# Will this change to a Trainium2 kernel pass its check?

The kernel runs 3 model parts in a row (mamba780, stable3, mt5d) on the 8 cores of one Trainium2 chip. It is written with Tile and Bass and kept as a source tree under src/, which a build step joins into one file. The check builds it, runs it in the instruction-level simulator with the race detector on, and compares the outputs with a reference. The source before the change passes.

## The change

~~~diff
--- a/src/common/stream.py
+++ b/src/common/stream.py
@@ -4,6 +4,7 @@
         self.tc, self.nc = tc, tc.nc
         self.ring = [tc.alloc_semaphore(f"load{i}") for i in range(DEPTH)]
         self.counts, self.issued, self.done = [0] * DEPTH, 0, None
+        self.gentle = False
     def enter(self, done):
         self.counts, self.done = [0] * DEPTH, done
     def load(self, tensor, out, source):
@@ -11,6 +12,9 @@
         sem = self.ring[slot]
         if self.counts[slot]:
             self.nc.sync.wait_ge(sem, self.counts[slot])
+        before = (self.issued - 1) % DEPTH
+        if self.gentle and self.counts[before]:
+            self.nc.sync.wait_ge(self.ring[before], self.counts[before])
         self.nc.sync.dma_start(out=out, in_=source).then_inc(sem, 16)
         self.issued += 1
         self.counts[slot] += 16
--- a/src/schedule.py
+++ b/src/schedule.py
@@ -28,10 +28,9 @@
         at.pid = nc.sync.partition_id()
         at.late = g.stream.vectors("m_late", nc.sync, m_load.late(m, ins, at.pid))
         m_load.weights(g, m, ins, at, at.pid)
-        s_load.cache(g, s.k[:1], ins["stable3_k_past"])
+        s_load.cache(g, s.k, ins["stable3_k_past"], range(1))
         g.stream.vectors("s_vectors", nc.sync, s_load.vectors(s, ins))
-        s_load.cache(g, s.k, ins["stable3_k_past"], 1)
-        s_load.projections(g, s, ins)
+        s_load.cache(g, s.k, ins["stable3_k_past"], range(1, 7))
         switch(g, LOG_EXP)
         at.ready = consts.build(g)
         at.cleared = links.clear(g, m)
@@ -54,56 +53,64 @@
         switch(g, LOG_EXP)
     x.deal(m.every[:].bitcast(INT32), m.mine[:].bitcast(INT32), "R p S c -> S p R c")
     with g.section("turn a"):
-        turns.turn("ADADADADADAD")
+        turns.turn("ADADADADA")
     with g.section("mamba out"):
         finish.finish(g, m, at)
     x.gather(m.y0[:], m.y[:], "R p c -> S p R c")
     nc.gpsimd.dma_start(out=by_core(outs[0][:, :]), in_=m.y0[:])
     with g.section("turn b"):
-        turns.turn("ADADADADADADAD")
+        turns.turn("DADADADA")
 def stable(g, m, s, t, at, x, ins, outs, turns):
     nc = g.nc
     with g.section("attention"):
         own = s_load.residual(g, s, m.y0, nc.gpsimd.partition_id())
         s_norm.stats(g, s, at, m.y0)
-        turns.turn("D")
+        nc.sync.wait_ge(g.dve.sem, at.arrived)
+        weights = s_load.projections(g, s, ins)
+        turns.tickets = dict(enumerate(s_load.cache(g, s.k, ins["stable3_k_past"], range(7, 12)), 7))
         s_norm.norm(g, s, at, m.y0)
-        turns.turn("ADA")
-        project.project(g, s, at, range(0, 5))
-        v_loads = s_load.cache(g, s.v[:4], ins["stable3_v_past"])
+        project.project(g, s, at, range(0, 5), weights)
+        v_loads = s_load.cache(g, s.v, ins["stable3_v_past"], range(8))
         nc.sync.wait_ge(*own)
         nc.sync.wait_ge(g.pe.sem, at.h_read)
-        v_loads += s_load.cache(g, s.v, ins["stable3_v_past"], 4)
+        v_loads += s_load.cache(g, s.v, ins["stable3_v_past"], range(8, 11))
         s_load.head_weights(g, s, ins, at.pid)
-        s_load.rest_weights(g, s, ins, at.pid)
+        v_loads += s_load.cache(g, s.v, ins["stable3_v_past"], range(11, 12))
+        g.stream.gentle = True
         for names, tiles in ((("w_q", "w_k", "w_v"), (t.wq, t.wk, t.wv)), (("w_ck", "w_cv", "w_cq"), (t.wck, t.wcv, t.wcq))):
             t_load.heads(g, ins, at.pid, names, tiles)
+        s_load.rest_weights(g, s, ins, at.pid)
         values.clear(g, s, at)
         project.turn(g, s, at, 0)
         queries.queries(g, s, at)
         project.turn(g, s, at, 1)
         project.product(g, s, at)
         softmax.new_scores(g, s, at)
-        scored = []
-        for n in range(sc.THIRDS):
-            if n == 2:
-                scores.rows(g, s, at, 0, scored[0])
-            scores.scores(g, s, at, turns, n)
-            scored.append(at.scored)
+        scores.scores(g, s, at, turns, 0)
+        first = at.scored
+        turns.turn("A")
+        scores.rows(g, s, at, 0, first)
+        softmax.powers(g, s, at, 0)
+        turns.turn("DA")
+        scores.scores(g, s, at, turns, 1)
+        second = at.scored
+        softmax.weights(g, s, at, 0)
+        turns.turn("A")
+        scores.rows(g, s, at, 1, second)
+        softmax.powers(g, s, at, 1)
+        turns.turn("AADA")
+        softmax.weights(g, s, at, 1)
+        turns.turn("DADAD")
+        scores.scores(g, s, at, turns, 2)
+        scores.rows(g, s, at, 2, at.scored)
+        softmax.powers(g, s, at, 2)
+        softmax.weights(g, s, at, 2)
         nc.sync.wait_ge(g.pe.sem, at.scored)
         t_load.rows(g, ins, "mem", t.mem)
         t_load.out_weights(g, ins, "w_o", t.wo)
         t_load.out_weights(g, ins, "w_co", t.wco)
         for name, tile in (("w_gate", t.wg), ("w_up", t.wu), ("w_down", t.wd)):
             t_load.rows(g, ins, name, tile)
-        softmax.powers(g, s, at, 0)
-        scores.rows(g, s, at, 1, scored[1])
-        softmax.weights(g, s, at, 0)
-        softmax.powers(g, s, at, 1)
-        scores.rows(g, s, at, 2, scored[2])
-        softmax.weights(g, s, at, 1)
-        softmax.powers(g, s, at, 2)
-        softmax.weights(g, s, at, 2)
         for n in range(sc.THIRDS):
             values.values(g, s, at, v_loads, n)
         values.new_weights(g, s, at)
@@ -114,24 +121,28 @@
         prepare.prepare(g, t)
         src.turn("ADADAD")
     with g.section("head out"):
-        out.out(g, s, s.y_head, s.x_head, s.wo_head, 2, slice(0, sc.HEAD_OUT))
+        span = slice(0, sc.HEAD_OUT)
+        out.add(g, s.y_head, s.x_head, 2, span, out.multiply(g, s, s.wo_head, 2, span))
     x.gather(t.x[:], s.y_head[:], "R p c -> S p R c")
-    with g.section("source keys"):
-        for half in range(2):
-            src.keys(half)
-        src.values()
-def decoder(g, s, t, at, x, ins, outs):
+    with g.section("rest out"):
+        for bank, span in ((4, slice(0, sc.MID_OUT)), (5, slice(sc.MID_OUT, sc.REST_OUT))):
+            out.add(g, s.y_rest, s.x_rest, bank, span, out.multiply(g, s, s.wo_rest, bank, span))
+    return src
+def decoder(g, s, t, at, x, ins, outs, src):
     nc = g.nc
     every1, every2 = (e[:].rearrange("p (r t) -> p r t", r=8) for e in (t.every1, t.every2))
     with g.section("own attention"):
         t_norm.norm(g, t, at, t.x, 0)
         own_attention.projections(g, t, at)
         own_attention.scores(g, t, at)
-        out.out(g, s, s.y_rest, s.x_rest, s.wo_rest, 1, slice(0, sc.MID_OUT))
+        src.keys(0)
         own_attention.mix(g, t, at)
+    x.gather(t.rests[:], s.y_rest[:], "R p c -> S p R c")
     x.gather(every1, t.mix[:], "R p t -> S p R t")
-    with g.section("clock a"):
-        warm(g, 7, 13)
+    with g.section("source keys"):
+        src.keys(1)
+        src.values()
+        warm(g, 5, 2)
     with g.section("cross attention"):
         halves = add_out.add_out(g, t, at, t.every1, t.wo, t.x, t.x1)
         t_norm.norm(g, t, at, t.x1, 1, halves)
@@ -139,13 +150,11 @@
         t_norm.spread(g, t, at)
         t_norm.queries(g, t, at, q, 3)
         cross_attention.scores(g, t, at)
-        out.out(g, s, s.y_rest, s.x_rest, s.wo_rest, 2, slice(sc.MID_OUT, sc.REST_OUT))
         cross_attention.softmax(g, t, at)
         cross_attention.mix(g, t, at)
     x.gather(every2, t.cmix[:], "R p t -> S p R t")
     with g.section("clock b"):
         warm(g, 7, 13)
-    x.gather(t.rests[:], s.y_rest[:], "R p c -> S p R c")
     with g.section("forward"):
         halves = add_out.add_out(g, t, at, t.every2, t.wco, t.x1, t.x2)
         for half in halves:
@@ -171,6 +180,6 @@
     t.gains = [g.vectors.add(ins["mt5d_" + name]) for name in ("g_a", "g_c", "g_m")]
     turns = keys.Keys(g, s)
     mamba(g, m, s, t, at, x, ins, outs, turns)
-    stable(g, m, s, t, at, x, ins, outs, turns)
-    decoder(g, s, t, at, x, ins, outs)
+    src = stable(g, m, s, t, at, x, ins, outs, turns)
+    decoder(g, s, t, at, x, ins, outs, src)
 
--- a/src/stable3/keys.py
+++ b/src/stable3/keys.py
@@ -4,6 +4,7 @@
 class Keys:
     def __init__(self, g, p):
         self.g, self.p, self.count, self.free, self.turned, self.open = g, p, 0, [None, None], {}, None
+        self.tickets = {}
     def turn(self, engines, warm_bank=None):
         g = self.g
         nc, pe, act, dve = g.nc, g.pe, g.act, g.dve
@@ -13,6 +14,9 @@
         for letter in engines:
             tile, at = self.p.k[self.count // c.TURNS], self.count % c.TURNS
             flat = tile[:, 1024 * at:1024 * at + 1024]
+            for load in {0: (2 * (self.count // c.TURNS),), 2: (2 * (self.count // c.TURNS) + 1,)}.get(at, ()):
+                if load in self.tickets:
+                    nc.tensor.wait_ge(*self.tickets[load])
             side = self.count % 2
             ps = g.arena.bank(6 + side, BF16)
             if self.free[side]:
--- a/src/stable3/load.py
+++ b/src/stable3/load.py
@@ -16,9 +16,9 @@
             rows = ins["stable3_" + name].rearrange("(p k) c -> p k c", k=c.KT)[:, c.GROUP * i:c.GROUP * (i + 1), :]
             tickets[i].append(g.stream.load(tile, tile[:, j], rows))
     return tickets
-def cache(g, tiles, source, start=0):
+def cache(g, tiles, source, loads=range(2 * c.PAIRS // c.IN_TILE)):
     tickets = []
-    for first in range(c.IN_TILE * start, c.IN_TILE * len(tiles), c.IN_LOAD):
+    for first in (c.IN_LOAD * i for i in loads):
         tile, at = tiles[first // c.IN_TILE][:].rearrange("p (m x) -> p m x", x=c.ROW), first % c.IN_TILE
         rows = source[2 * first:2 * (first + c.IN_LOAD)].rearrange("(m q) h (hi lo) e -> (q h hi) m (lo e)", q=2, lo=c.LOW)
         tickets.append(g.stream.load(tiles[first // c.IN_TILE], tile[:, at:at + c.IN_LOAD, :], rows))
--- a/src/stable3/out.py
+++ b/src/stable3/out.py
@@ -1,13 +1,15 @@
 from concourse import mybir
 from src.stable3 import config as c
 Alu = mybir.AluOpType
-def out(g, p, y, x, weights, bank, cols):
-    nc, pe, dve = g.nc, g.pe, g.dve
+def multiply(g, p, weights, bank, cols):
     ps = g.arena.bank(bank)[:, :cols.stop - cols.start]
     for i in range(32):
-        last = nc.tensor.matmul(ps, p.every[:, c.B * i:c.B * i + 128], weights[:, i, cols], start=i == 0, stop=i == 31)
-    done = pe.up(last)
-    nc.vector.wait_ge(pe.sem, done)
-    dve.up(nc.vector.tensor_tensor(y[:, cols], ps[:c.B], x[:, cols], Alu.add))
-    g.finished(p.every, weights, y, x, g.arena.pairs[bank // 2])
+        last = g.nc.tensor.matmul(ps, p.every[:, c.B * i:c.B * i + 128], weights[:, i, cols], start=i == 0, stop=i == 31)
+    done = g.pe.up(last)
+    g.finished(p.every, weights, g.arena.pairs[bank // 2])
+    return done
+def add(g, y, x, bank, cols, done):
+    g.nc.vector.wait_ge(g.pe.sem, done)
+    g.dve.up(g.nc.vector.tensor_tensor(y[:, cols], g.arena.bank(bank)[:c.B, :cols.stop - cols.start], x[:, cols], Alu.add))
+    g.finished(y, x, g.arena.pairs[bank // 2])
 
--- a/src/stable3/project.py
+++ b/src/stable3/project.py
@@ -1,12 +1,15 @@
 from concourse import mybir
 from src.stable3 import config as c
 Act, Alu, Axis = mybir.ActivationFunctionType, mybir.AluOpType, mybir.AxisListType
-def project(g, p, at, groups):
+def project(g, p, at, groups, tickets):
     nc, pe, act, dve = g.nc, g.pe, g.act, g.dve
     if 0 in groups:
         nc.tensor.wait_ge(dve.sem, at.ht_dve)
         nc.tensor.wait_ge(act.sem, at.ht_act)
     for kt in range(c.GROUP * groups.start, c.GROUP * groups.stop):
+        if kt % c.GROUP == 0:
+            for ticket in tickets[kt // c.GROUP]:
+                nc.tensor.wait_ge(*ticket)
         tile = p.w[kt // c.GROUP]
         for i in range(3):
             last = nc.tensor.matmul(g.arena.bank(2 + i)[:c.B, :c.OWN], p.ht[:, kt, :], tile[:, i, kt % c.GROUP, :],
~~~

## Review

The diff reorders key transposes, scores and softmax in src/schedule.py, moves loads of the key cache, and adds waits. The first question, from the hunk of src/schedule.py, is what order of sections, loads and waits the old schedule has around these places.

~~~text
$ cat -n src/schedule.py | sed -n '1,80p'
1	from types import SimpleNamespace
2	from concourse import mybir
3	import concourse.bass as bass
4	from src.common import consts
5	from src.common.clock import warm
6	from src.common.tables import EXP_TANH, LOG_EXP, switch
7	from src.mamba780 import conv, decay, finish, gate, links, mix
8	from src.mamba780 import load as m_load
9	from src.mamba780 import norm as m_norm
10	from src.mt5d import add_out, cross_attention, forward, own_attention, prepare, source
11	from src.mt5d import load as t_load
12	from src.mt5d import norm as t_norm
13	from src.stable3 import config as sc
14	from src.stable3 import keys, masks, out, project, queries, scores, softmax, values
15	from src.stable3 import load as s_load
16	from src.stable3 import norm as s_norm
17	Engine = mybir.EngineType
18	ORDERED = {Engine.PE, Engine.Activation, Engine.DVE, Engine.Pool}
19	INT32 = mybir.dt.int32
20	def by_core(columns):
21	    return columns.rearrange("t (r c) -> t r c", r=8)
22	def mamba(g, m, s, t, at, x, ins, outs, turns):
23	    nc = g.nc
24	    with g.section("mamba in"):
25	        at.x = g.stream.vectors("m_x", nc.scalar, [(m.x, m.x[:], ins["mamba780_x"][:, :])])
26	        at.early = g.stream.vectors("m_early", nc.scalar, m_load.early(m, ins))
27	        at.rows = g.stream.vectors("rows", nc.scalar, g.vectors.loads)
28	        at.pid = nc.sync.partition_id()
29	        at.late = g.stream.vectors("m_late", nc.sync, m_load.late(m, ins, at.pid))
30	        m_load.weights(g, m, ins, at, at.pid)
31	        s_load.cache(g, s.k[:1], ins["stable3_k_past"])
32	        g.stream.vectors("s_vectors", nc.sync, s_load.vectors(s, ins))
33	        s_load.cache(g, s.k, ins["stable3_k_past"], 1)
34	        s_load.projections(g, s, ins)
35	        switch(g, LOG_EXP)
36	        at.ready = consts.build(g)
37	        at.cleared = links.clear(g, m)
38	        masks.masks(g, s, at)
39	        conv.diagonals(g, m, at, range(3, 5), at.early, 7)
40	        m_norm.norm(g, m, at)
41	        decay.steps(g, m, at)
42	        switch(g, EXP_TANH)
43	        conv.diagonals(g, m, at, range(0, 3), at.late, 6)
44	        at.pair = conv.conv(g, m, at, m.w_pair, at.w_pair, (3, 2), (4, 5))
45	        decay.fade(g, m, at)
46	        at.vectors = g.vectors.turn(g, at.rows, 7)
47	        gate.gate(g, m, at)
48	        links.links(g, m, at)
49	        conv.skips(g, m, at)
50	        at.val = conv.conv(g, m, at, m.w_val, at.w_val, (0, 3), (6, 7))
51	        links.weighted(g, m, at)
52	        mix.mix(g, m, at)
53	        mix.parts(g, m, at)
54	        switch(g, LOG_EXP)
55	    x.deal(m.every[:].bitcast(INT32), m.mine[:].bitcast(INT32), "R p S c -> S p R c")
56	    with g.section("turn a"):
57	        turns.turn("ADADADADADAD")
58	    with g.section("mamba out"):
59	        finish.finish(g, m, at)
60	    x.gather(m.y0[:], m.y[:], "R p c -> S p R c")
61	    nc.gpsimd.dma_start(out=by_core(outs[0][:, :]), in_=m.y0[:])
62	    with g.section("turn b"):
63	        turns.turn("ADADADADADADAD")
64	def stable(g, m, s, t, at, x, ins, outs, turns):
65	    nc = g.nc
66	    with g.section("attention"):
67	        own = s_load.residual(g, s, m.y0, nc.gpsimd.partition_id())
68	        s_norm.stats(g, s, at, m.y0)
69	        turns.turn("D")
70	        s_norm.norm(g, s, at, m.y0)
71	        turns.turn("ADA")
72	        project.project(g, s, at, range(0, 5))
73	        v_loads = s_load.cache(g, s.v[:4], ins["stable3_v_past"])
74	        nc.sync.wait_ge(*own)
75	        nc.sync.wait_ge(g.pe.sem, at.h_read)
76	        v_loads += s_load.cache(g, s.v, ins["stable3_v_past"], 4)
77	        s_load.head_weights(g, s, ins, at.pid)
78	        s_load.rest_weights(g, s, ins, at.pid)
79	        for names, tiles in ((("w_q", "w_k", "w_v"), (t.wq, t.wk, t.wv)), (("w_ck", "w_cv", "w_cq"), (t.wck, t.wcv, t.wcq))):
80	            t_load.heads(g, ins, at.pid, names, tiles)
~~~

The old order is printed: 12 turns in turn a, 14 in turn b, then D and ADA. The hunk calls turns.turn with other counts and scores between them. From the hunk of keys.py, what does turn count, and which state does it leave for scores?

~~~text
$ cat -n src/stable3/keys.py | sed -n '1,60p'
1	from src.common.arena import BF16
2	from src.common.clock import warm
3	from src.stable3 import config as c
4	class Keys:
5	    def __init__(self, g, p):
6	        self.g, self.p, self.count, self.free, self.turned, self.open = g, p, 0, [None, None], {}, None
7	    def turn(self, engines, warm_bank=None):
8	        g = self.g
9	        nc, pe, act, dve = g.nc, g.pe, g.act, g.dve
10	        if self.open is not g.open:
11	            self.open, self.free, self.turned = g.open, [None, None], {}
12	        start = self.count // c.TURNS
13	        for letter in engines:
14	            tile, at = self.p.k[self.count // c.TURNS], self.count % c.TURNS
15	            flat = tile[:, 1024 * at:1024 * at + 1024]
16	            side = self.count % 2
17	            ps = g.arena.bank(6 + side, BF16)
18	            if self.free[side]:
19	                nc.tensor.wait_ge(*self.free[side])
20	            for i in range(8):
21	                last = nc.tensor.transpose(ps[:, 128 * i:128 * i + 128], flat[:, 128 * i:128 * i + 128], g.consts.ident[:])
22	            done = pe.up(last)
23	            if warm_bank is not None:
24	                warm(g, warm_bank, 2)
25	            count, engine, copy = (act, nc.scalar, nc.scalar.copy) if letter == "A" else (dve, nc.vector, nc.vector.tensor_copy)
26	            engine.wait_ge(pe.sem, done)
27	            self.free[side] = self.turned[letter] = count.sem, count.up(copy(flat, ps))
28	            self.count += 1
29	        g.finished(g.consts.ident, g.arena.pairs[3], *self.p.k[start:-(-self.count // c.TURNS)])
~~~

From the hunk of schedule.py, scores.scores receives turns and now runs while turns are interleaved. Which keys does each third need, which banks does it write, and does it call turn itself?

~~~text
$ cat -n src/stable3/scores.py | sed -n '1,60p'
1	from src.stable3 import config as c
2	def scores(g, p, at, keys, n):
3	    nc, pe, dve = g.nc, g.pe, g.dve
4	    banks = g.arena.pairs[(1, 0, 1)[n]]
5	    for ready in [*at.qb, *keys.turned.values()]:
6	        nc.tensor.wait_ge(*ready)
7	    if n == 1:
8	        nc.tensor.wait_ge(g.act.sem, at.new)
9	    elif n == 2:
10	        nc.tensor.wait_ge(dve.sem, at.st[0])
11	    for i in range(c.IN_THIRD):
12	        pair = c.IN_THIRD * n + i
13	        tile, done = p.k[pair // c.IN_TILE], 0
14	        for j, (first, shifts) in enumerate(c.CUTS):
15	            count, chunk, col = len(shifts), 128 * (5 * (pair % c.IN_TILE) + j), 64 * i + 8 * first
16	            last = nc.tensor.matmul(banks[:, col:col + 8 * count], tile[:, chunk:chunk + 128], p.qb[:, done:done + count, pair, :],
17	                                    start=(i % 8, j) == (0, 0), stop=(i % 8, j) == (7, 4), skip_group_check=True)
18	            done += count
19	    at.scored = pe.up(last)
20	    g.finished(p.qb, *p.k[2 * n:2 * n + 2], banks)
21	def rows(g, p, at, n, scored):
22	    nc, pe, dve = g.nc, g.pe, g.dve
23	    banks = g.arena.pairs[(1, 0, 1)[n]]
24	    nc.vector.wait_ge(pe.sem, scored)
25	    for quarter in range(4):
26	        quad = slice(32 * quarter, 32 * quarter + 32)
27	        src = banks[quad, :].rearrange("p (i s x l) -> p x s i l", s=c.LOW, x=4, l=2)[:, quarter]
28	        at.st[n] = dve.up(nc.vector.transpose(p.st[quad, n, :], src))
29	    g.finished(p.st, banks)
~~~

In keys.py, lines 10 and 11 reset turned solely inside turn, and scores.py line 5 waits on keys.turned. The new attention section calls no turns.turn before the first scores call. Where are sections, finished, stream.enter and semaphore clears defined, so it can be seen whether counts from an earlier section still hold?

~~~text
$ grep -rnE 'def section|def finished|\.enter\(|\.open\b|sem_clear|clear_sem|\.turned|def up|class |\.done\b|^[A-Z_, ]+ = ' src
src/main.py:12:CORES = ("core_a", "core_b", "hbm")
src/stable3/queries.py:6:    nc.tensor.wait_ge(dve.sem, at.turned)
src/stable3/config.py:1:B = 96
src/stable3/config.py:2:PAIRS = B // 2
src/stable3/config.py:3:D = 2560
src/stable3/config.py:4:INNER, REPEAT = 1536, 1024
src/stable3/config.py:5:KT = D // 128
src/stable3/config.py:6:GROUP = 4
src/stable3/config.py:7:HEADS = 4
src/stable3/config.py:8:HEAD = 80
src/stable3/config.py:9:ROT = 10
src/stable3/config.py:10:LOW = 8
src/stable3/config.py:11:ROW = HEAD * LOW
src/stable3/config.py:12:OWN = HEADS * HEAD
src/stable3/config.py:13:EPS = 1e-6
src/stable3/config.py:14:SCALE = 0.111803399
src/stable3/config.py:15:HEAD_OUT, MID_OUT, TAIL_OUT = 96, 96, 128
src/stable3/config.py:16:REST_OUT = MID_OUT + TAIL_OUT
src/stable3/config.py:17:THIRDS, IN_THIRD = 3, 16
src/stable3/config.py:18:SPAN = 32 * LOW
src/stable3/config.py:19:HIDE = -1e30
src/stable3/config.py:20:IN_TILE = 8
src/stable3/config.py:21:IN_LOAD = 4
src/stable3/config.py:22:TURNS = IN_TILE * ROW // 1024
src/stable3/config.py:23:CUTS = []
src/stable3/project.py:29:    at.turned = dve.up(nc.vector.tensor_tensor(out[:, :, :2 * c.ROT], p.straight[:, i], p.swap[:, i].rearrange("p h s r -> p h (s r)"), Alu.add))
src/stable3/project.py:35:    nc.vector.wait_ge(dve.sem, at.turned)
src/stable3/plan.py:3:class Plan:
src/stable3/scores.py:5:    for ready in [*at.qb, *keys.turned.values()]:
src/stable3/keys.py:4:class Keys:
src/stable3/keys.py:6:        self.g, self.p, self.count, self.free, self.turned, self.open = g, p, 0, [None, None], {}, None
src/stable3/keys.py:10:        if self.open is not g.open:
src/stable3/keys.py:11:            self.open, self.free, self.turned = g.open, [None, None], {}
src/stable3/keys.py:27:            self.free[side] = self.turned[letter] = count.sem, count.up(copy(flat, ps))
src/mamba780/config.py:1:D = 1536
src/mamba780/config.py:2:KT = D // 128
src/mamba780/config.py:3:OWN = 3072 // 8
src/mamba780/config.py:4:INNER = 3072
src/mamba780/config.py:5:TILES = OWN // 128
src/mamba780/config.py:6:HEADS = 6
(101 lines in all)
~~~

config.py gives TURNS as 8*640/1024 = 5, so six k tiles need 30 turns, but the output was cut before the section code. From the files of src/common, which lines hold section, finished, up, open and the clears, with the DEPTH of the stream?

~~~text
$ grep -rnE 'def |clear|self\.open|DEPTH|reset|wait_ge' src/common
src/common/clock.py:3:def warm(g, bank, count):
src/common/section.py:2:    def __init__(self, tc, name):
src/common/section.py:4:    def up(self, instruction):
src/common/section.py:9:    def __init__(self, tc, arena, consts, vectors, stream):
src/common/section.py:12:        self.open = None
src/common/section.py:13:    def section(self, name):
src/common/section.py:15:    def finished(self, *tensors):
src/common/section.py:18:                self.open.done.setdefault((count.sem, count.n), []).extend(t[:] for t in tensors)
src/common/section.py:20:    def __init__(self, program, name):
src/common/section.py:23:    def __enter__(self):
src/common/section.py:31:    def __exit__(self, *error):
src/common/arena.py:6:    def __init__(self, arena, start, end):
src/common/arena.py:8:    def again(self, skip=0):
src/common/arena.py:10:    def take(self, name, shape, dtype, owner=None):
src/common/arena.py:22:    def __init__(self, nc, stack):
src/common/arena.py:29:    def bank(self, i, dtype=F32):
src/common/stream.py:1:DEPTH = 8
src/common/stream.py:3:    def __init__(self, tc):
src/common/stream.py:5:        self.ring = [tc.alloc_semaphore(f"load{i}") for i in range(DEPTH)]
src/common/stream.py:6:        self.counts, self.issued, self.done = [0] * DEPTH, 0, None
src/common/stream.py:7:    def enter(self, done):
src/common/stream.py:8:        self.counts, self.done = [0] * DEPTH, done
src/common/stream.py:9:    def load(self, tensor, out, source):
src/common/stream.py:10:        slot = self.issued % DEPTH
src/common/stream.py:13:            self.nc.sync.wait_ge(sem, self.counts[slot])
src/common/stream.py:19:    def vectors(self, name, engine, loads, *sources):
src/common/tables.py:2:def switch(g, name):
src/common/consts.py:5:    def __init__(self, region):
src/common/consts.py:7:        def take(name, shape, dtype):
src/common/consts.py:17:def build(program):
src/common/consts.py:26:            nc.gpsimd.wait_ge(pool.sem, filled)
src/common/vectors.py:4:    def __init__(self, region):
src/common/vectors.py:8:    def add(self, source):
src/common/vectors.py:14:    def turn(self, g, ticket, bank):
src/common/vectors.py:17:        nc.tensor.wait_ge(*ticket)
src/common/vectors.py:19:        nc.vector.wait_ge(pe.sem, done)
src/common/exchange.py:3:    def __init__(self, collective):
src/common/exchange.py:5:    def gather(self, every, mine, pattern):
src/common/exchange.py:9:    def deal(self, every, mine, pattern):
src/common/norms.py:4:def rsqrt(nc, out, ssq, scale, eps):
~~~

Section code is in src/common/section.py, and DEPTH is 8. What happens at the entry of a section: are the engine counts fresh, which would make stale turned tickets point at counts of another section?

~~~text
$ cat -n src/common/section.py | sed -n '1,60p'
1	class Count:
2	    def __init__(self, tc, name):
3	        self.sem, self.n = tc.alloc_semaphore(name), 0
4	    def up(self, instruction):
5	        instruction.then_inc(self.sem, 1)
6	        self.n += 1
7	        return self.n
8	class Program:
9	    def __init__(self, tc, arena, consts, vectors, stream):
10	        self.tc, self.nc, self.arena, self.consts, self.vectors, self.stream = tc, tc.nc, arena, consts, vectors, stream
11	        self.pe, self.act, self.dve, self.pool = (Count(tc, n) for n in ("pe", "act", "dve", "pool"))
12	        self.open = None
13	    def section(self, name):
14	        return Section(self, name)
15	    def finished(self, *tensors):
16	        for count in (self.pe, self.act, self.dve, self.pool):
17	            if count.n:
18	                self.open.done.setdefault((count.sem, count.n), []).extend(t[:] for t in tensors)
19	class Section:
20	    def __init__(self, program, name):
21	        self.program, self.done = program, {}
22	        self.guard = program.tc.tile_critical(name=name, done=self.done)
23	    def __enter__(self):
24	        p = self.program
25	        for count in (p.pe, p.act, p.dve, p.pool):
26	            count.n = 0
27	        p.open = self
28	        p.stream.enter(self.done)
29	        self.guard.__enter__()
30	        return self
31	    def __exit__(self, *error):
32	        self.program.open = None
33	        return self.guard.__exit__(*error)
~~~

Section entry zeroes all counts, so turned tickets of turn b carry counts of another section, and keys.py line 11 starts free at None. Which lines of src/stable3 use banks and waits?

~~~text
$ grep -rnE 'arena\.|(tensor|scalar|vector|gpsimd|sync)\.wait_ge|\bact\.up|act\.sem' src/stable3
src/stable3/norm.py:11:    nc.vector.wait_ge(dve.sem, sums)
src/stable3/norm.py:13:    nc.scalar.wait_ge(dve.sem, mean)
src/stable3/norm.py:15:        squares = act.up(nc.scalar.activation(p.h[:, span], x[:, span], Act.Square, bias=p.mean[:], accum_out=p.sq[:, i:i + 1]))
src/stable3/norm.py:16:    nc.vector.wait_ge(act.sem, squares)
src/stable3/norm.py:18:    nc.scalar.wait_ge(dve.sem, var)
src/stable3/norm.py:19:    log = act.up(nc.scalar.activation(p.log[:], p.var[:], Act.Ln, scale=1.0 / c.D, bias=k.eps6[:]))
src/stable3/norm.py:20:    nc.scalar.wait_ge(act.sem, log)
src/stable3/norm.py:21:    at.rstd = act.up(nc.scalar.activation(p.rstd[:], p.log[:], Act.Exp, scale=-0.5))
src/stable3/norm.py:26:    nc.vector.wait_ge(act.sem, at.rstd)
src/stable3/norm.py:29:    nc.tensor.wait_ge(dve.sem, at.h)
src/stable3/norm.py:30:    nc.vector.wait_ge(pool.sem, at.gain)
src/stable3/norm.py:31:    nc.scalar.wait_ge(pool.sem, at.gain)
src/stable3/norm.py:33:        ps = g.arena.bank(bank, BF16)
src/stable3/norm.py:41:                at.ht_act = act.up(nc.scalar.activation(p.ht[:, kt, :], src, Act.Identity, scale=gain, bias=bias))
src/stable3/norm.py:44:    g.finished(y0, p.mean, p.h, p.rstd, p.gain, p.ht, k.ident, g.arena.pairs[0], g.arena.pairs[2])
src/stable3/queries.py:5:    ps = g.arena.bank(5, BF16)[:c.HEAD, :c.HEADS * c.B]
src/stable3/queries.py:6:    nc.tensor.wait_ge(dve.sem, at.turned)
src/stable3/queries.py:10:    nc.vector.wait_ge(pe.sem, done)
src/stable3/queries.py:12:    nc.tensor.wait_ge(dve.sem, qt)
src/stable3/queries.py:16:        out = g.arena.bank(side)[:, :c.HEADS * c.B]
src/stable3/queries.py:18:            nc.tensor.wait_ge(*free[side])
src/stable3/queries.py:24:    g.finished(p.qk, p.qt, p.shift, p.qb, k.ident, g.arena.pairs[0], g.arena.pairs[2])
src/stable3/masks.py:7:    nc.vector.wait_ge(pool.sem, at.ready["ident32"])
src/stable3/masks.py:17:    nc.gpsimd.wait_ge(pool.sem, filled)
src/stable3/values.py:6:    nc.gpsimd.wait_ge(pe.sem, at.qkv)
src/stable3/values.py:13:    nc.vector.wait_ge(dve.sem, at.p_new)
src/stable3/values.py:16:    nc.tensor.wait_ge(dve.sem, spread)
src/stable3/values.py:17:    ps = g.arena.bank(1)[:c.B, :c.HEADS]
src/stable3/values.py:19:    nc.vector.wait_ge(pe.sem, done)
src/stable3/values.py:22:    g.finished(p.p_spread, p.by_pair, p.p_new, p.by_head, p.new_diag, k.ident32, g.arena.pairs[0])
src/stable3/values.py:25:    mix = g.arena.bank(5)[:, :c.HEADS * c.B].rearrange("p (h b) -> p b h", h=c.HEADS)
src/stable3/values.py:26:    nc.tensor.wait_ge(dve.sem, at.pb[n])
src/stable3/values.py:30:            nc.tensor.wait_ge(*tickets[pair // c.IN_LOAD])
src/stable3/values.py:38:    g.finished(p.pb, *p.v[2 * n:2 * n + 2], g.arena.pairs[2])
src/stable3/values.py:41:    mix = g.arena.bank(5)[:c.HEAD, :c.HEADS * c.B].rearrange("p (h b) -> p h b", h=c.HEADS)
src/stable3/values.py:42:    nc.tensor.wait_ge(dve.sem, at.new_diag)
src/stable3/values.py:46:    nc.vector.wait_ge(pe.sem, done)
src/stable3/values.py:48:    g.finished(p.v_new, p.new_diag, p.mix, g.arena.pairs[2])
src/stable3/project.py:7:        nc.tensor.wait_ge(dve.sem, at.ht_dve)
src/stable3/project.py:8:        nc.tensor.wait_ge(act.sem, at.ht_act)
(82 lines in all)
~~~

That list was cut at 40 lines, yet norm.py 15 to 21 shows the act counts before queries. No softmax line appeared. From the hunk, softmax.powers and weights now run between thirds: which waits and tiles do they use, and where is at.new set?

~~~text
$ cat -n src/stable3/softmax.py | sed -n '1,75p'
1	from concourse import mybir
2	from src.stable3 import config as c
3	Act, Alu, Axis = mybir.ActivationFunctionType, mybir.AluOpType, mybir.AxisListType
4	def new_scores(g, p, at):
5	    nc, pe, act, dve = g.nc, g.pe, g.act, g.dve
6	    at.mask = dve.up(nc.vector.tensor_scalar(p.mask[:], p.by_side[:].unsqueeze(1).unsqueeze(3).to_broadcast([128, c.LOW, 2, 16]), -c.HIDE, c.HIDE, Alu.mult, Alu.add))
7	    ps = g.arena.bank(0)[:, :c.THIRDS]
8	    nc.tensor.wait_ge(dve.sem, at.s_spread)
9	    nc.tensor.wait_ge(*at.qb[0])
10	    done = pe.up(nc.tensor.matmul(ps, p.s_spread[:].rearrange("p q a i l -> p (q a i l)"), p.third[:], start=True, stop=True))
11	    nc.scalar.wait_ge(pe.sem, done)
12	    at.new = act.up(nc.scalar.copy(p.new[:], ps))
13	    g.finished(p.s_spread, p.third, p.new, p.by_side, p.mask, g.arena.pairs[0])
14	def powers(g, p, at, n):
15	    nc, act, dve = g.nc, g.act, g.dve
16	    one = slice(n, n + 1)
17	    nc.vector.wait_ge(dve.sem, max(at.st[n], at.mask))
18	    nc.vector.wait_ge(act.sem, at.new)
19	    top = dve.up(nc.vector.tensor_tensor_reduce(p.st[:, n, :], p.st[:, n, :], p.mask[:].rearrange("p s l i -> p (s l i)"), 1.0, p.new[:, one],
20	                                                Alu.add, Alu.max, p.top[:, one]))
21	    nc.vector.wait_ge(dve.sem, top)
22	    shift = dve.up(nc.vector.tensor_scalar(p.shift_by[:, one], p.top[:, one], -c.SCALE, None, Alu.mult))
23	    nc.scalar.wait_ge(dve.sem, shift)
24	    act.up(nc.scalar.activation(p.e[:, n, :], p.st[:, n, :], Act.Exp, bias=p.shift_by[:, one], scale=c.SCALE, accum_out=p.total[:, one]))
25	    at.powers[n] = act.up(nc.scalar.activation(p.p_new[:, one], p.new[:, one], Act.Exp, bias=p.shift_by[:, one], scale=c.SCALE))
26	    g.finished(p.top, p.st, p.mask, p.shift_by, p.e, p.total, p.p_new, p.new)
27	def weights(g, p, at, n):
28	    nc, act, dve, pool = g.nc, g.act, g.dve, g.pool
29	    one = slice(n, n + 1)
30	    nc.vector.wait_ge(act.sem, at.powers[n])
31	    total = dve.up(nc.vector.tensor_tensor(p.total[:, one], p.total[:, one], p.p_new[:, one], Alu.add))
32	    nc.vector.wait_ge(dve.sem, total)
33	    inverse = dve.up(nc.vector.reciprocal(p.inverse[:, one], p.total[:, one]))
34	    nc.vector.wait_ge(dve.sem, inverse)
35	    scaled = dve.up(nc.vector.tensor_scalar(p.p[:, n, :], p.e[:, n, :], p.inverse[:, one], None, Alu.mult))
36	    at.p_new = dve.up(nc.vector.tensor_tensor(p.p_new[:, one], p.p_new[:, one], p.inverse[:, one], Alu.mult))
37	    nc.vector.wait_ge(dve.sem, scaled)
38	    nc.vector.wait_ge(pool.sem, at.pb_zero)
39	    for quarter in range(4):
40	        quad = slice(32 * quarter, 32 * quarter + 32)
41	        at.pb[n] = dve.up(nc.vector.transpose(p.pb[quad, n, :, :, 2 * quarter:2 * quarter + 2], p.p[quad, n, :].rearrange("p (s x) -> p s x", s=c.LOW)))
42	    g.finished(p.e, p.total, p.p_new, p.inverse, p.p, p.pb)
~~~

softmax.py 7 and 12 set at.new from bank 0 and powers and weights use no bank; scores.py 7 to 10 waits for at.new and st[0]. The decoder hunk moves src.keys(0) into own attention. Which banks, tiles and waits do turn, keys and values of the source use?

~~~text
$ cat -n src/mt5d/source.py | sed -n '1,75p'
1	from src.common.arena import BF16
2	from src.mt5d import config as c
3	class Source:
4	    def __init__(self, g, p):
5	        self.g, self.p, self.count, self.free = g, p, 0, {}
6	    def turn(self, engines):
7	        g, p = self.g, self.p
8	        nc, pe, act, dve = g.nc, g.pe, g.act, g.dve
9	        for letter in engines:
10	            kt, side = self.count, self.count % 2
11	            ps = g.arena.bank(6 + side, BF16)[:, :c.MEM]
12	            if side in self.free:
13	                nc.tensor.wait_ge(*self.free[side])
14	            for m in range(c.MT):
15	                last = nc.tensor.transpose(ps[:, 128 * m:128 * m + 128], p.mem[:, m, 128 * kt:128 * kt + 128], g.consts.ident[:])
16	            done = pe.up(last)
17	            count, engine, copy = (act, nc.scalar, nc.scalar.copy) if letter == "A" else (dve, nc.vector, nc.vector.tensor_copy)
18	            engine.wait_ge(pe.sem, done)
19	            self.free[side] = count.sem, count.up(copy(p.mt[:, kt, :], ps))
20	            self.count += 1
21	        g.finished(p.mem, p.mt, g.consts.ident, g.arena.pairs[3])
22	    def keys(self, half):
23	        g, p = self.g, self.p
24	        nc, pe, act = g.nc, g.pe, g.act
25	        ps = g.arena.bank(half)[:, :c.MEM // 2]
26	        cols = slice(c.MEM // 2 * half, c.MEM // 2 * (half + 1))
27	        for kt in range(c.KT):
28	            last = nc.tensor.matmul(ps, p.wck[:, kt, :], p.mt[:, kt, cols], start=kt == 0, stop=kt == c.KT - 1)
29	        done = pe.up(last)
30	        nc.scalar.wait_ge(pe.sem, done)
31	        act.up(nc.scalar.copy(p.ckt[:, cols], ps))
32	        g.finished(p.mt, p.wck, p.ckt, g.arena.pairs[0])
33	    def values(self):
34	        g, p = self.g, self.p
35	        nc, pe, act = g.nc, g.pe, g.act
36	        ps = g.arena.bank(7)[:, :c.MT * c.OWN].rearrange("p (m c) -> p m c", m=c.MT)
37	        for m in range(c.MT):
38	            for kt in range(c.KT):
39	                last = nc.tensor.matmul(ps[:, m, :], p.mt[:, kt, 128 * m:128 * m + 128], p.wcv[:, kt, :], start=kt == 0, stop=kt == c.KT - 1)
40	        done = pe.up(last)
41	        nc.scalar.wait_ge(pe.sem, done)
42	        for i, cols in enumerate((slice(0, 64), slice(64, 96))):
43	            act.up(nc.scalar.copy(p.cv[:, :, i, cols], ps[:, :, cols]))
44	        g.finished(p.mt, p.wcv, p.cv, g.arena.pairs[3])
~~~

The hunk places src.keys(0) between own_attention.scores and own_attention.mix. Which banks do own_attention.projections, scores and mix hold at that point, and what waits protect them?

~~~text
$ cat -n src/mt5d/own_attention.py | sed -n '1,75p'
1	from concourse import mybir
2	from src.common.arena import BF16
3	from src.mt5d import config as c
4	from src.mt5d.norm import project, queries, spread
5	Act, Alu, Axis = mybir.ActivationFunctionType, mybir.AluOpType, mybir.AxisListType
6	def projections(g, p, at):
7	    nc, k, pe, act, dve = g.nc, g.consts, g.pe, g.act, g.dve
8	    q = project(g, p, at, p.wq, 3)
9	    keys = project(g, p, at, p.wk, 4)
10	    ps = g.arena.bank(5)[:c.T, :c.OWN]
11	    for kt in range(c.KT):
12	        last = nc.tensor.matmul(ps, p.xt[:, kt, :], p.wv[:, kt, :], start=kt == 0, stop=kt == c.KT - 1)
13	    v = pe.up(last)
14	    spread(g, p, at)
15	    queries(g, p, at, q, 3)
16	    nc.vector.wait_ge(pe.sem, keys)
17	    at.kt = dve.up(nc.vector.tensor_tensor(p.kt[:], g.arena.bank(4)[:, :c.T], p.rb[:], Alu.mult))
18	    nc.scalar.wait_ge(pe.sem, v)
19	    nc.scalar.wait_ge(act.sem, at.rstd)
20	    for i, cols in enumerate((slice(0, 64), slice(64, 96))):
21	        at.v = act.up(nc.scalar.activation(p.v[:, i, cols], ps[:, cols], Act.Copy, scale=p.rstd[:]))
22	    g.finished(p.wq, p.wk, p.wv, p.xt, p.qt, p.kt, p.v, p.rb, p.rstd, *g.arena.pairs[1:3])
23	def scores(g, p, at):
24	    nc, k, pe, act, dve = g.nc, g.consts, g.pe, g.act, g.dve
25	    ps = g.arena.bank(6)[:c.T, :2 * c.T].rearrange("p (i r) -> p i r", i=2)
26	    nc.tensor.matmul(ps, k.ident[:c.T, :c.T], p.hide[:], start=True, stop=False, skip_group_check=True)
27	    nc.tensor.wait_ge(dve.sem, at.kt)
28	    for i in range(2):
29	        last = nc.tensor.matmul(ps[:, i, :], p.qt[:, i, :], p.kt[:], start=False, stop=i == 1, skip_group_check=True)
30	    scored = pe.up(last)
31	    nc.vector.wait_ge(pe.sem, scored)
32	    top = dve.up(nc.vector.tensor_reduce(p.top[:], ps, Axis.X, Alu.max))
33	    nc.vector.wait_ge(dve.sem, top)
34	    bias = dve.up(nc.vector.tensor_scalar(p.bias[:], p.top[:], -c.SCALE, None, Alu.mult))
35	    nc.scalar.wait_ge(dve.sem, bias)
36	    for i in range(2):
37	        at.e = act.up(nc.scalar.activation(p.e[:, i, :], ps[:, i, :], Act.Exp, bias=p.bias[:, i:i + 1], scale=c.SCALE, accum_out=p.total[:, i:i + 1]))
38	    g.finished(p.hide, p.qt, p.kt, p.top, p.bias, p.e, p.total, k.ident, g.arena.pairs[3])
39	def mix(g, p, at):
40	    nc, k, pe, act, dve = g.nc, g.consts, g.pe, g.act, g.dve
41	    nc.vector.wait_ge(act.sem, at.e)
42	    inverse = dve.up(nc.vector.reciprocal(p.inverse[:], p.total[:]))
43	    nc.vector.wait_ge(dve.sem, inverse)
44	    pt = g.arena.bank(7, BF16)[:c.T, :2 * c.T]
45	    for i in range(2):
46	        scaled = dve.up(nc.vector.tensor_scalar(p.p[:, i, :], p.e[:, i, :], p.inverse[:, i:i + 1], None, Alu.mult))
47	        nc.tensor.wait_ge(dve.sem, scaled)
48	        last = nc.tensor.transpose(pt[:, c.T * i:c.T * i + c.T], p.p[:, i, :], k.ident[:c.T, :c.T])
49	    turned = pe.up(last)
50	    nc.vector.wait_ge(pe.sem, turned)
51	    copied = dve.up(nc.vector.tensor_copy(p.pt[:], pt))
52	    nc.tensor.wait_ge(dve.sem, copied)
53	    nc.tensor.wait_ge(act.sem, at.v)
54	    mix = g.arena.bank(3)[:c.OWN, :c.T]
55	    for i in range(2):
56	        last = nc.tensor.matmul(mix, p.v[:, i, :], p.pt[:, c.T * i:c.T * i + c.T], start=i == 0, stop=i == 1)
57	    mixed = pe.up(last)
58	    nc.vector.wait_ge(pe.sem, mixed)
59	    dve.up(nc.vector.tensor_copy(p.mix[:], mix))
60	    g.finished(p.e, p.total, p.inverse, p.p, p.pt, p.v, p.mix, k.ident, g.arena.pairs[1], g.arena.pairs[3])
~~~

keys(0) takes bank 0, while own_attention.py 8 to 54 names banks 3 to 7, so those do not meet; norm's banks stay unread. The next question, from the moved projections and the earlier gather into t.rests: where does src/stable3/plan.py place tiles?

~~~text
$ cat -n src/stable3/plan.py | sed -n '1,80p'
1	from src.common.arena import BF16, F32
2	from src.stable3 import config as c
3	class Plan:
4	    def __init__(self, r):
5	        def take(region, name, shape, dtype):
6	            tensor = region.take("s_" + name, shape, dtype)
7	            setattr(self, name, tensor)
8	        keys, values, first, second, third = (x.again() for x in (r.keys, r.values, r.first, r.second, r.third))
9	        self.k = [keys.take(f"s_k{i}", [128, c.IN_TILE * c.ROW], BF16) for i in range(c.PAIRS // c.IN_TILE)]
10	        self.v = [values.take(f"s_v{i}", [128, c.IN_TILE * c.ROW], BF16) for i in range(c.PAIRS // c.IN_TILE)]
11	        self.w = [third.take(f"s_w{i}", [128, 3, c.GROUP, c.OWN], BF16) for i in range(c.KT // c.GROUP)]
12	        take(first, "wo_head", [c.HEAD, 32, c.HEAD_OUT], BF16)
13	        take(first, "wo_rest", [c.HEAD, 32, c.REST_OUT], BF16)
14	        take(r.values.again(49920), "h", [128, c.D], BF16)
15	        take(second, "every", [c.HEAD, 32 * c.B + 32], BF16)
16	        for name, shape, dtype in (
17	            ("gb", [128, 2, c.KT], BF16), ("gain", [128, 2, c.KT], F32), ("turn", [c.B, 2, 2 * c.ROT], BF16),
18	            ("sums", [128, 3], F32), ("weights", [128, 3], F32), ("mean", [128, 1], F32), ("sq", [128, 2], F32), ("var", [128, 1], F32),
19	            ("log", [128, 1], F32), ("rstd", [128, 1], F32),
20	            ("ht", [128, c.KT, c.B], BF16), ("qk", [c.B, 2, c.OWN], BF16), ("straight", [c.B, 2, c.HEADS, 2 * c.ROT], F32), ("swap", [c.B, 2, c.HEADS, 2, c.ROT], F32),
21	            ("v_new", [c.B, c.OWN], BF16), ("s_new", [c.B, c.HEADS], F32),
22	            ("qt", [c.HEAD, c.B, c.HEADS], BF16), ("shift", [c.HEAD, 320], BF16),
23	            ("new", [128, c.THIRDS], F32), ("top", [128, c.THIRDS], F32), ("shift_by", [128, c.THIRDS], F32), ("total", [128, c.THIRDS], F32),
24	            ("p_new", [128, c.THIRDS], F32), ("inverse", [128, c.THIRDS], F32),
25	            ("by_seq", [c.B, 2, 16], F32),
26	            ("third", [c.B, c.THIRDS], F32),
27	            ("by_pair", [128, 16, 2], F32),
28	            ("by_head", [128, 2, 2], F32),
29	            ("by_side", [128, 2], F32),
30	            ("x_head", [c.B, c.HEAD_OUT], BF16), ("x_rest", [c.B, c.REST_OUT], BF16),
31	        ):
32	            take(r.rest, name, shape, dtype)
33	        work = r.third.again()
34	        for name, shape, dtype in (
35	            ("product", [c.B, c.HEADS, c.HEAD], F32), ("s_spread", [c.B, 2, 2, 16, 2], F32), ("qb", [128, 12, c.PAIRS, 2 * c.HEADS], BF16),
36	            ("mask", [128, c.LOW, 2, 16], F32), ("st", [128, c.THIRDS, c.SPAN], F32), ("e", [128, c.THIRDS, c.SPAN], BF16), ("p", [128, c.THIRDS, c.SPAN], BF16),
37	            ("pb", [128, c.THIRDS, c.LOW, c.IN_THIRD, 2 * c.HEADS], BF16), ("p_spread", [128, c.THIRDS, 32], F32),
38	            ("new_diag", [c.B, c.HEADS, c.B], BF16), ("mix", [c.HEAD, c.HEADS, c.B], BF16),
39	            ("y_head", [c.B, c.HEAD_OUT], BF16), ("y_rest", [c.B, c.REST_OUT], BF16),
40	        ):
41	            take(work, name, shape, dtype)
42	        self.spare = work
43	        self.gaps = [second, first, r.rest]
~~~

plan.py puts w and the work tiles from third, h at byte 49920 of values against v4's range of 40960 to 51200, and y_rest in work. The next question is where at.arrived is set, where t.rests is named, and who uses banks 0, 1, 6 and 7 by number or variable.

~~~text
$ grep -rnE 'at\.arrived|at\.h_read =|"?rests"?[ ,:\[]|"ckt"|spare|gaps|arena\.bank\((0|1|6|7|bank)\b' src
src/main.py:28:        t = DecoderPlan(arena, s.spare, s.gaps)
src/main.py:29:        inboxes = [m.every, m.y0, s.every, t.x, t.rests, t.every1, t.every2, t.every3, t.last]
src/stable3/norm.py:10:    sums = at.arrived = dve.up(nc.vector.tensor_reduce(p.sums[:], x.rearrange("p (i c) -> p i c", i=3), Axis.X, Alu.add))
src/stable3/norm.py:33:        ps = g.arena.bank(bank, BF16)
src/stable3/norm.py:36:        at.h_read = pe.up(turned)
src/stable3/values.py:17:    ps = g.arena.bank(1)[:c.B, :c.HEADS]
src/stable3/plan.py:42:        self.spare = work
src/stable3/plan.py:43:        self.gaps = [second, first, r.rest]
src/stable3/softmax.py:7:    ps = g.arena.bank(0)[:, :c.THIRDS]
src/stable3/out.py:6:    ps = g.arena.bank(bank)[:, :cols.stop - cols.start]
src/stable3/keys.py:17:            ps = g.arena.bank(6 + side, BF16)
src/mamba780/mix.py:27:        ps = g.arena.bank(bank)[:, :2 * c.OUT]
src/mamba780/decay.py:32:        ps = g.arena.bank(bank)[:, :128 * n]
src/mamba780/conv.py:7:    tp = g.arena.bank(bank, BF16)
src/mamba780/finish.py:7:    ps = g.arena.bank(0)[:, :c.OUT]
src/mamba780/finish.py:8:    sq = at.arrived = dve.up(nc.vector.tensor_reduce(p.sq[:], p.every[:, :, c.OUT:].bitcast(F32).rearrange("p r c -> p (r c)"), Axis.X, Alu.add))
src/schedule.py:148:    x.gather(t.rests[:], s.y_rest[:], "R p c -> S p R c")
src/schedule.py:162:    nc.sync.dma_start(out=by_core(outs[1][:, 768:1536]), in_=t.rests[:, :, :sc.MID_OUT])
src/schedule.py:163:    nc.sync.dma_start(out=by_core(outs[1][:, 1536:]), in_=t.rests[:, :, sc.MID_OUT:])
src/common/clock.py:4:    k, out = g.consts, g.arena.bank(bank)[:, :COLUMNS]
src/common/vectors.py:16:        ps = g.arena.bank(bank, BF16)[:, :ROWS]
src/mt5d/norm.py:43:    ps = g.arena.bank(bank)[:, :c.T]
src/mt5d/norm.py:51:    ps = g.arena.bank(bank)[:, :c.T]
src/mt5d/source.py:11:            ps = g.arena.bank(6 + side, BF16)[:, :c.MEM]
src/mt5d/source.py:36:        ps = g.arena.bank(7)[:, :c.MT * c.OWN].rearrange("p (m c) -> p m c", m=c.MT)
src/mt5d/own_attention.py:25:    ps = g.arena.bank(6)[:c.T, :2 * c.T].rearrange("p (i r) -> p i r", i=2)
src/mt5d/own_attention.py:44:    pt = g.arena.bank(7, BF16)[:c.T, :2 * c.T]
src/mt5d/plan.py:4:    def __init__(self, r, spare, gaps):
src/mt5d/plan.py:7:        for region, names in zip(gaps, (("wq", "wk"), ("wv", "wck", "wcv"), ("wcq",))):
src/mt5d/plan.py:15:            ("every3", [c.T, 8, c.OWN]), ("last", [c.T, 8, c.OWN]), ("rests", [c.T, 8, 224]),
src/mt5d/plan.py:24:            take(spare, name, shape, BF16)
src/mt5d/plan.py:30:            ("mt", [128, c.KT, c.MEM], BF16), ("ckt", [128, c.MEM], BF16), ("ce", [c.T, 2, c.MEM], BF16), ("cp", [c.T, 2, c.MEM], BF16),
src/mt5d/forward.py:9:        ps = g.arena.bank(bank)[:, :c.HT * c.T]
src/mt5d/forward.py:19:        ps = g.arena.bank(bank)[:, :c.HT * c.T].rearrange("p (m t) -> p m t", m=c.HT)
src/mt5d/forward.py:43:    ps = g.arena.bank(0)[:c.T, :c.OWN]
~~~

In the last lines, norm.py line 10 sets at.arrived in stats, and plan.py of mt5d gives rests its own name beside every3, though its region was not printed. The bank users of mt5d norm at lines 43 and 51 take the bank as a parameter, for which own_attention.py passes 3 and 4, but norm's other banks stay unread, so bank 0 against keys(0) stays partly open. How does the changed kernel come out?

## Verdict

1. Of the 30 key turns (TURNS is 5, six tiles) the change puts 13 into the attention, and it loads k halves 7 to 11 and w there. Turn a and b give 9 + 8 = 17; turns before thirds 1 and 2 reach 20 and 30, which k[2:4] and k[4:6] need; third 0 needs 10.
2. Loads 0 to 6 cover turns 0 to 16. Turn 17 is tile 3, at 2, and waits for load 7; later tiles wait at 0 and 2. project waits for its w tickets.
3. The first scores call sees turned from turn b, with 4 copies per engine, although section.py 26 zeroes counts. Those waits are weak but are met by earlier norm work; k[0:2] was turned in earlier sections, whose ends finished records in done. No deadlock.
4. Pair 1 is reused by third 2 after st[0] (scores.py 10); pair 0 by third 1 after at.new. In softmax, powers and weights use no bank; new_scores uses bank 0. Turns keep banks 6 and 7; projection banks in the remainder of project.py were not read.
5. v[4] overlaps h at 49920; loads 8 and later still follow h_read. at.arrived comes from stats (norm.py 10), so its sync wait ends.
6. keys(0) uses bank 0; own_attention.py itself names banks 3 to 7. Open: banks of mt5d norm, and the region of rests; both likely safe. The kernel likely passes.

Forecast: passes.

## The check

~~~text
tile_stack_mamba780_stable3_mt5d.py: 43 modules, 1534 lines
Relative error of output 0 in the simulator: 3.768e-03
Relative error of output 1 in the simulator: 4.822e-03
Relative error of output 2 in the simulator: 7.800e-03
1 passed
~~~

## What the pass rests on

The check's result was 1 passed, with relative errors of 3.768e-03, 4.822e-03 and 7.800e-03. The added wait of Keys.turn on the tickets of k loads 7 to 11 is new and carries the move of these loads into attention. What does the check report when it is gone?

Keys.turn makes the tensor engine wait for the ticket of a k load before it transposes that half tile. Loads 7 to 11 are now issued by sync inside the attention section, the same section that turns k[3] from at 2 on, k[4] and k[5]. The waits of project cover the w loads, which are issued before these k loads. Without the ticket no wait that was read orders the DMA write of the k half before the transpose reads it, so the race detector should report these two accesses.

~~~diff
--- a/src/stable3/keys.py
+++ b/src/stable3/keys.py
@@ -15,8 +15,7 @@
             tile, at = self.p.k[self.count // c.TURNS], self.count % c.TURNS
             flat = tile[:, 1024 * at:1024 * at + 1024]
             for load in {0: (2 * (self.count // c.TURNS),), 2: (2 * (self.count // c.TURNS) + 1,)}.get(at, ()):
-                if load in self.tickets:
-                    nc.tensor.wait_ge(*self.tickets[load])
+                pass
             side = self.count % 2
             ps = g.arena.bank(6 + side, BF16)
             if self.free[side]:
~~~

The likely report is a data race: a RaceCondition between the DMA write of a k tile, likely s_k3, and the tensor engine's transpose of it in attention.

~~~text
tile_stack_mamba780_stable3_mt5d.py: 43 modules, 1533 lines
E   concourse.bass_interp.WorkerRaceCondition: Worker process crashed during simulation: 1 (exit code 1), 2 (exit code 1), 3 (exit code 1), 4 (exit code 1), 5 (exit code 1), 6 (exit code 1), 7 (exit code 1), 8 (exit code 1)
E   Worker 1 raised bass_rust.RaceCondition: Single-core race (core 0)
E   READ(timed_kernel/s_k3_158) without proper synchronization with prior op WRITE(timed_kernel/s_k3_158) that updates load2 to 64, but this READ only waited on load2 >= 48. The prior op is SDMA packets on HWDGE queue of SP (qSPDynamicHW) engines 0,1,2,3,4,5,6,7,8,9,10,11,12,13,14,15 (#35 on engine 0).
E   Prior Instruction I-991 :  SP DMACopy wait:S[pe]>=40 out=[dt.bfloat16@timed_kernel/s_k3_158_set+2560:[[5120, 128], [640, 4], [1, 640]]] in=[dt.bfloat16@stable3_k_past_set+2293760:[[640, 128], [81920, 4], [1, 640]]] queue=qSPDynamicHW mode=Copy oob_is_err=True cce_op=AluOpType.bypass single_packet=False ant_dge_precooked=True  update:S[load2]+=16 layer=timed_kernel
E   Current Instruction I-1372 :  PE Matmult out=[dt.bfloat16@pair3_set+1536:[[2048, 128], [1, 128]]] in=[dt.bfloat16@timed_kernel/ident_94_set:[[128, 128], [1, 128]], dt.bfloat16@timed_kernel/s_k3_158_set+2560:[[5120, 128], [1, 128]]] start_tensor_calc=True stop_tensor_calc=True is_transpose=True tile_size=(128, 128) tile_position=(0, 0)  layer=timed_kernel
E   Prior WRITE AP: PhysicalAccessPattern(ap=[[5120, 128], [640, 4], [1, 640]], offset=2560, dtype=dt.bfloat16, dynamic_ap_info=None, memref='timed_kernel/s_k3_158', memsetref='timed_kernel/s_k3_158_set', shape_register=None, bass_ap=None)
E   Current READ AP: PhysicalAccessPattern(ap=[[5120, 128], [1, 128]], offset=2560, dtype=dt.bfloat16, dynamic_ap_info=None, memref='timed_kernel/s_k3_158', memsetref='timed_kernel/s_k3_158_set', shape_register=None, bass_ap=None)
E   Shadow view of prior WRITE:835
E   Shadow view of current READ:1093
E   Prior Instruction Traceback:
E     File "test_sim_stack_mamba780_stable3_mt5d.py", line 1161, in test_tile_stack_mamba780_stable3_mt5d
E       _rtest()
E     File "test_sim_stack_mamba780_stable3_mt5d.py", line 867, in test_tile_stack_mamba780_stable3_mt5d
E       _ret = tile_stack_mamba780_stable3_mt5d_kernel(tc, ins, outs)
E     File "src/main.py:33, in tile_stack_mamba780_stable3_mt5d_kernel
E       schedule__run(g, m, s, t, common_exchange__Exchange(cc), ins, outs)
E     File "src/schedule.py:183, in schedule__run
E       src = schedule__stable(g, m, s, t, at, x, ins, outs, turns)
E     File "src/schedule.py:70, in schedule__stable
E       turns.tickets = dict(enumerate(stable3_load__cache(g, s.k, ins["stable3_k_past"], range(7, 12)), 7))
E     File "src/stable3/load.py:24, in stable3_load__cache
E       tickets.append(g.stream.load(tiles[first // stable3_config__IN_TILE], tile[:, at:at + stable3_config__IN_LOAD, :], rows))
E     File "src/common/stream.py:18, in load
E       self.nc.sync.dma_start(out=out, in_=source).then_inc(sem, 16)
E   Current Instruction Traceback:
E     File "test_sim_stack_mamba780_stable3_mt5d.py", line 1161, in test_tile_stack_mamba780_stable3_mt5d
E       _rtest()
E     File "test_sim_stack_mamba780_stable3_mt5d.py", line 867, in test_tile_stack_mamba780_stable3_mt5d
E       _ret = tile_stack_mamba780_stable3_mt5d_kernel(tc, ins, outs)
E     File "src/main.py:33, in tile_stack_mamba780_stable3_mt5d_kernel
E       schedule__run(g, m, s, t, common_exchange__Exchange(cc), ins, outs)
E     File "src/schedule.py:183, in schedule__run
E       src = schedule__stable(g, m, s, t, at, x, ins, outs, turns)
E     File "src/schedule.py:91, in schedule__stable
E       turns.turn("A")
E     File "src/stable3/keys.py:24, in turn
E       last = nc.tensor.transpose(ps[:, 128 * i:128 * i + 128], flat[:, 128 * i:128 * i + 128], g.consts.ident[:])
E   caused by RuntimeError: in instruction I-1372: OpDebugInfo(OpDebugInfoData { op_name: None, tensorizer_id: None, filename: Some("tile_stack_mamba780_stable3_mt5d.py"), lineno: Some(945), bass_funcname: Some("stable3_keys__Keys.turn"), kernel_name: Some("test_tile_stack_mamba780_stable3_mt5d:timed_kernel"), 
E   (The other workers' errors are in this exception's `raised`, and on stderr.)
1 failed
~~~

## Why

The changed schedule issues k loads 7 to 11 on the sync queue inside the attention section, where Keys.turn in src/stable3/keys.py transposes their halves. The added tensor-engine wait on each load's ticket orders the DMA write before the transpose, and with it the check passed. With those waits removed, the run ended in a RaceCondition on s_k3 at offset 2560: the write brings load2 to 64, while the transpose had only waited for 48. That report names one half of s_k3, so the tickets for s.k[4] and s.k[5] are not shown separately. The runs also do not isolate the w tickets in project.py. In these versions, transposes of k halves held where the load was issued in an earlier section or its ticket was awaited first; within one section without that wait, one raced.

Read before the verdict: src/schedule.py:1-80, src/stable3/keys.py:1-60, src/stable3/scores.py:1-60, src/common/section.py:1-60, src/stable3/softmax.py:1-75, src/mt5d/source.py:1-75, src/mt5d/own_attention.py:1-75, src/stable3/plan.py:1-80.
